# Will this change to a Trainium2 kernel pass its check?

The kernel runs 3 model parts in a row (gptneo, difft, gpt2xl) on the 8 cores of one Trainium2 chip. It is written with Tile and Bass and kept as a source tree under src/, which a build step joins into one file. The check builds it, runs it in the instruction-level simulator with the race detector on, and compares the outputs with a reference. The source before the change passes.

## The change

~~~diff
--- a/src/gptneo/ffn.py
+++ b/src/gptneo/ffn.py
@@ -8,25 +8,30 @@
 UP = M // 2
 def hidden(k, g):
     return (k.m.hid0, k.m.hid1, k.m.hid2)[g]
-def up(k, at, n, g, j):
-    m, s, pe, act = k.m, k.s, k.pe, k.act
+def up(k, at, n, g, j, i):
+    if i == 0:
+        at["up", g] = n
+        n += 1
+    m, s, pe, act, slot = k.m, k.s, k.pe, k.act, at["up", g]
     h = hT(k, g)
     nt = len(GROUPS[g])
     w = nt * 128
-    b = n % G
-    if j == 0:
+    b = slot % G
+    if i == 0 and j == 0:
         pe.wait_ge(getattr(s, f"ag_h{g}"), 16)
-    if g == 0 and j == 0:
-        landed(pe, k, J["up0"])
-        landed(pe, k, J["up1"])
-    pe.wait_ge(s.gfree[b], n // G)
-    for i in range(2):
-        col = (2 * j + i) * 128
-        out = k.bank[b][:, i * w : i * w + w].rearrange("p (r t) -> p r t", r=8)
-        for c in range(C):
-            last = pe.matmul(out, m.up[:, c, col : col + 128], h[:, :, c, :], start=c == 0, stop=c == C - 1)
+        if g == 0:
+            landed(pe, k, J["up0"])
+            landed(pe, k, J["up1"])
+    if i == 0:
+        pe.wait_ge(s.gfree[b], slot // G)
+    col = (2 * j + i) * 128
+    out = k.bank[b][:, i * w : i * w + w].rearrange("p (r t) -> p r t", r=8)
+    for c in range(C):
+        last = pe.matmul(out, m.up[:, c, col : col + 128], h[:, :, c, :], start=c == 0, stop=c == C - 1)
+    if i == 0:
+        return n
     last.then_inc(s.gfull[b], 1)
-    act.wait_ge(s.gfull[b], n // G + 1)
+    act.wait_ge(s.gfull[b], slot // G + 1)
     for i in range(2):
         c = 2 * j + i
         last = act.activation(
@@ -35,8 +40,7 @@
             func=ACT.Gelu_apprx_tanh, bias=m.vc1[:, B_UP + c : B_UP + c + 1],
         )
     last.then_inc(s.gfree[b], 1)
-    at["up", g] = n
-    return n + 1
+    return n
 def down(k, at, n, x, u):
     m, s, pe = k.m, k.s, k.pe
     i, cb = u // 4, u % 4
--- a/src/schedule.py
+++ b/src/schedule.py
@@ -69,12 +69,13 @@
         n = go(k, at, n, *steps)
     return n
 def feed(k, at, n):
-    up, down = (lambda g, j: (ffn.up, g, j)), (lambda g, u: (ffn.down, g, u))
+    half, down = (lambda g, j, i: (ffn.up, g, j, i)), (lambda g, u: (ffn.down, g, u))
+    up = lambda g, *js: [half(g, j, i) for j in js for i in range(2)]
     n = go(
-        k, at, n, (attn.scores, 4), up(0, 0), (attn.weights, 4), (exchange.attn_fold, 1), (attn.mix, 4), (exchange.attn_centre, 1), (oproj.tile, 4),
-        (load, lambda k, end: dplan.attention_loads(k, end) + xplan.query_loads(k, end), ("o", 4)), (exchange.attn_norm, 1, True), up(0, 1), up(0, 2),
-        (exchange.attn_fold, 2), up(0, 3), (exchange.attn_centre, 2), up(1, 0), (exchange.attn_norm, 2, True),
-        *(up(1, j) for j in range(1, 4)), *(up(2, j) for j in range(4)),
+        k, at, n, (attn.scores, 4), *up(0, 0), (attn.weights, 4), (attn.mix, 4), half(0, 1, 0), (exchange.attn_fold, 1), (oproj.tile, 4),
+        (load, lambda k, end: dplan.attention_loads(k, end) + xplan.query_loads(k, end), ("o", 4)), (exchange.attn_centre, 1), half(0, 1, 1),
+        (exchange.attn_norm, 1, True), *up(0, 2), (exchange.attn_fold, 2), half(0, 3, 0), (exchange.attn_centre, 2), half(0, 3, 1),
+        (exchange.attn_norm, 2, True), *up(1, *range(4)), *up(2, *range(4)),
         (load, dplan.gate_loads, ("up", 2)),
     )
     q, kk = 0, 1
@@ -90,8 +91,8 @@
     up, down = (lambda g, c: (dffn.up, g, c)), (lambda g, u: (dffn.down, g, u))
     n = go(
         k, at, n, (dqkv.heads, 1, q), (dqkv.heads, 1, kk), (dqkv.turn, 1, q), (dqkv.values, 1), (neo_out.last,), (dex.attn_fold, 0), (dqkv.turn, 1, kk),
-        (dqkv.heads, 2, q), (rows.prepare, 0, k.m.y0T[:], E["d3"]), (dattn.scores, 1), (dex.attn_norm, 0, False), (rows.publish, 0, k.m.y0T[:]),
-        (dattn.weights, 1), (dattn.turn, 1),
+        (dqkv.heads, 2, q), (rows.prepare, 0, k.m.y0T[:], E["d3"]), (dattn.scores, 1), (dattn.weights, 1), (dattn.turn, 1),
+        (dex.attn_norm, 0, False), (rows.publish, 0, k.m.y0T[:]),
         (dqkv.heads, 2, kk), (dattn.scores, 2), (dattn.mix, 1), (dqkv.turn, 2, q), (dqkv.values, 2), (load, xplan.first_keys, ("dv", 2)),
         (dattn.weights, 2), (dattn.out, 1), (doproj.tile, 1), (dattn.turn, 2), (dqkv.turn, 2, kk), (dattn.mix, 2), up(0, 0), (dattn.out, 2),
         (doproj.tile, 2), up(0, 1), (own.fetch,), (dattn.scores, 3), up(0, 2), up(0, 3), (dattn.weights, 3), (dattn.turn, 3), down(0, 0),
@@ -104,12 +105,11 @@
         (load, xplan.up_load), up(1, 2), up(1, 3), (xattn.mix,), (load, xplan.down_loads), down(1, 0), down(1, 1), down(1, 2),
         (xblocks.oproj,), *(down(1, u) for u in range(3, 6)), (xex.attn_out,), up(2, 0), (rows.arrived, 0), (dex.fold_out, 1), up(2, 1), up(2, 2),
         (rows.prepare, 1, k.m.y1T[:, :, :48], E["e1"]), (rows.publish, 1, k.m.y1T[:, :, :48]), up(2, 3), (xblocks.up,), *(down(2, u) for u in range(3)),
-        (rows.arrived, 1),
     )
 def gpt2xl(k, at, n):
     last, y2 = k.m.y1T[:, :, 48:], k.m.y2T[:]
     go(
-        k, at, n, (xblocks.down,), (dex.fold_out, 2), (rows.prepare, 2, last, E["e2"]), (rows.publish, 2, last), (xex.fold_out,),
+        k, at, n, (xblocks.down,), (rows.arrived, 1), (dex.fold_out, 2), (rows.prepare, 2, last, E["e2"]), (rows.publish, 2, last), (xex.fold_out,),
         (rows.prepare, 3, y2, E["x1"]), (rows.publish, 3, y2), (rows.arrived, 2), (rows.arrived, 3),
     )
 
~~~

## Review

The change splits ffn.up into halves and reorders steps in src/schedule.py. This read of src/schedule.py is to find how go, load and the counter n drive the steps, and which steps stand around the moved ones.

~~~text
$ cat -n src/schedule.py | sed -n '1,80p'
1	from src import layout, sections
2	from src.common import consts, own, rows, stream
3	from src.common.ctx import G
4	from src.difft import attn as dattn
5	from src.difft import exchange as dex
6	from src.difft import ffn as dffn
7	from src.difft import oproj as doproj
8	from src.difft import plan as dplan
9	from src.difft import prep as dprep
10	from src.difft import qkv as dqkv
11	from src.gpt2xl import attn as xattn
12	from src.gpt2xl import blocks as xblocks
13	from src.gpt2xl import enter as xenter
14	from src.gpt2xl import exchange as xex
15	from src.gpt2xl import keys as xkeys
16	from src.gpt2xl import plan as xplan
17	from src.gpt2xl import qkv as xqkv
18	from src.gptneo import attn, exchange, ffn, norm_in, oproj, own_in, plan, qkv
19	from src.gptneo import config as neo
20	from src.gptneo import out as neo_out
21	from src.loads import J
22	from src.order import E
23	def run(k):
24	    layout.take(k)
25	    with sections.section(k):
26	        at = {}
27	        n = front(k, at)
28	        n = feed(k, at, n)
29	        n = difft(k, at, n)
30	        gpt2xl(k, at, n)
31	        sections.finish(k)
32	    sections.store(k)
33	def go(k, at, n, *steps):
34	    for step, *args in steps:
35	        after = step(k, at, n, *args)
36	        n = n if after is None else after
37	    return n
38	def load(k, at, n, make, *slots):
39	    stream.issue(k, J, make(k, *([(k.s.gfull[at[j] % G], at[j] // G + 1)] for j in slots)))
40	def front(k, at):
41	    first, rest = plan.loads(k, consts.loads(k))
42	    stream.issue(k, J, first)
43	    k.pid = k.sp.partition_id()
44	    stream.issue(k, J, rest(dplan.small(k) + xplan.small(k)))
45	    k.act.preload_act_table_set(own.TABLE)
46	    consts.fill(k)
47	    n = go(k, at, 0, (norm_in.stats, 0))
48	    consts.build(k)
49	    n = go(k, at, n, (norm_in.scale, 0), (norm_in.turn, 0, 0), (norm_in.turn, 0, 1))
50	    for t in range(neo.T):
51	        steps = [
52	            (norm_in.stats, t + 1), (qkv.queries, t), (attn.scores, t - 1), (norm_in.scale, t + 1), (qkv.keys, t), (norm_in.turn, t + 1, 0),
53	            (attn.weights, t - 1), (qkv.values, t), (attn.mix, t - 1), (norm_in.turn, t + 1, 1), (oproj.tile, t - 1),
54	        ]
55	        steps = [s for s in steps if 0 <= s[1] < neo.T]
56	        if t == 2:
57	            steps += [(consts.vectors, i) for i in range(5)]
58	        if t == 3:
59	            steps.insert(2, (consts.settle,))
60	            steps.insert(4, (own_in.load, 0))
61	            steps.insert(8, (own_in.load, 1))
62	            steps.insert(11, (exchange.attn_fold, 0))
63	            steps.append((exchange.attn_centre, 0))
64	        if t == 4:
65	            steps = [
66	                (qkv.queries, 4), (exchange.attn_norm, 0, False), (qkv.keys, 4), (attn.scores, 3), (qkv.values, 4), (attn.weights, 3), (attn.mix, 3),
67	                (oproj.tile, 3),
68	            ]
69	        n = go(k, at, n, *steps)
70	    return n
71	def feed(k, at, n):
72	    up, down = (lambda g, j: (ffn.up, g, j)), (lambda g, u: (ffn.down, g, u))
73	    n = go(
74	        k, at, n, (attn.scores, 4), up(0, 0), (attn.weights, 4), (exchange.attn_fold, 1), (attn.mix, 4), (exchange.attn_centre, 1), (oproj.tile, 4),
75	        (load, lambda k, end: dplan.attention_loads(k, end) + xplan.query_loads(k, end), ("o", 4)), (exchange.attn_norm, 1, True), up(0, 1), up(0, 2),
76	        (exchange.attn_fold, 2), up(0, 3), (exchange.attn_centre, 2), up(1, 0), (exchange.attn_norm, 2, True),
77	        *(up(1, j) for j in range(1, 4)), *(up(2, j) for j in range(4)),
78	        (load, dplan.gate_loads, ("up", 2)),
79	    )
80	    q, kk = 0, 1
~~~

src/schedule.py lines 73-78 show the old order in feed, in which each up was whole. This read of src/gptneo/ffn.py is to find which tiles, banks and semaphores ffn.up and its consumers use.

~~~text
$ cat -n src/gptneo/ffn.py | sed -n '1,70p'
1	from src.common import exchange, rows
2	from src.common.ctx import ACT, G
3	from src.common.stream import landed
4	from src.gptneo.config import A, B_UP, C, DOWN, GROUP_OF, GROUPS, M
5	from src.gptneo.exchange import hT, send
6	from src.loads import J
7	from src.order import E
8	UP = M // 2
9	def hidden(k, g):
10	    return (k.m.hid0, k.m.hid1, k.m.hid2)[g]
11	def up(k, at, n, g, j):
12	    m, s, pe, act = k.m, k.s, k.pe, k.act
13	    h = hT(k, g)
14	    nt = len(GROUPS[g])
15	    w = nt * 128
16	    b = n % G
17	    if j == 0:
18	        pe.wait_ge(getattr(s, f"ag_h{g}"), 16)
19	    if g == 0 and j == 0:
20	        landed(pe, k, J["up0"])
21	        landed(pe, k, J["up1"])
22	    pe.wait_ge(s.gfree[b], n // G)
23	    for i in range(2):
24	        col = (2 * j + i) * 128
25	        out = k.bank[b][:, i * w : i * w + w].rearrange("p (r t) -> p r t", r=8)
26	        for c in range(C):
27	            last = pe.matmul(out, m.up[:, c, col : col + 128], h[:, :, c, :], start=c == 0, stop=c == C - 1)
28	    last.then_inc(s.gfull[b], 1)
29	    act.wait_ge(s.gfull[b], n // G + 1)
30	    for i in range(2):
31	        c = 2 * j + i
32	        last = act.activation(
33	            out=hidden(k, g)[:, c, :, :].rearrange("p t (r a) -> p r t a", a=A),
34	            in_=k.bank[b][:, i * w : i * w + w].rearrange("p (r t a) -> p r t a", r=8, t=nt),
35	            func=ACT.Gelu_apprx_tanh, bias=m.vc1[:, B_UP + c : B_UP + c + 1],
36	        )
37	    last.then_inc(s.gfree[b], 1)
38	    at["up", g] = n
39	    return n + 1
40	def down(k, at, n, x, u):
41	    m, s, pe = k.m, k.s, k.pe
42	    i, cb = u // 4, u % 4
43	    g = GROUP_OF[DOWN[x][i]]
44	    hid = hidden(k, g)[:, :, DOWN[x][i] - GROUPS[g][0], :]
45	    part, after = exchange.buffer(k, E[f"d{x}"])[0], exchange.free(k, E[f"d{x}"])
46	    b = n % G
47	    if u == 0:
48	        pe.wait_ge(s.gfree[at["up", g] % G], at["up", g] // G + 1)
49	    if x == 0 and u == 0:
50	        landed(pe, k, J["dn0"])
51	        landed(pe, k, J["dn1"])
52	    pe.wait_ge(s.gfree[b], n // G)
53	    for c in range(M):
54	        last = pe.matmul(k.bank[b][:], hid[:, c, :], m.dn[:, c, cb * 512 : cb * 512 + 512], start=c == 0, stop=c == M - 1)
55	    last.then_inc(s.gfull[b], 1)
56	    rows.evacuate(k, n, part[:, i, cb * 512 : cb * 512 + 512], 512, after)
57	    at["dn", x] = n
58	    if u == 4 * len(DOWN[x]) - 1:
59	        send(k, DOWN[x], E[f"d{x}"], n, getattr(s, f"a2a_d{x}"))
60	    return n + 1
~~~

src/gptneo/ffn.py lines 16-39 show that PE waits gfree, fills gfull, ACT drains gfull and frees. This read is to find G.

~~~text
$ cat -n src/common/ctx.py | sed -n '1,80p'
1	import types
2	from concourse import mybir
3	BF16, F32 = mybir.dt.bfloat16, mybir.dt.float32
4	ACT = mybir.ActivationFunctionType
5	ALU = mybir.AluOpType
6	AX = mybir.AxisListType
7	ALL = ("core_a", "core_b", "hbm")
8	CORES = 8
9	G = 4
10	EPS = 1e-05
11	class Ctx:
12	    def __init__(self, tc, ins, outs):
13	        self.tc, self.nc, self.ins, self.outs = tc, tc.nc, ins, outs
14	        self.pe, self.act, self.dve = self.nc.tensor, self.nc.scalar, self.nc.vector
15	        self.pool, self.sp = self.nc.gpsimd, self.nc.sync
16	        self.m, self.s = types.SimpleNamespace(), types.SimpleNamespace()
17	        self.bank, self.placed = [], []
~~~

The printed ffn.py lines 45 and 56 use exchange.buffer and rows for down, and src/schedule.py moves attn_fold, attn_centre and attn_norm. Which slots, engines and semaphores do those functions of src/gptneo/exchange.py use?

~~~text
$ cat -n src/gptneo/exchange.py | sed -n '1,80p'
1	from src.common import exchange, own, rows
2	from src.common.ctx import ALU
3	from src.gptneo.config import A, B_DOWN, B_M, C, D, G_M, GROUPS
4	from src.order import E, Q
5	def tokens(tiles):
6	    return slice(tiles[0] * A, (tiles[-1] + 1) * A)
7	def send(k, tiles, x, n, rx):
8	    rows.complete(k.pool, k, n)
9	    src, read = exchange.buffer(k, x)
10	    t0, nt = tiles[0], len(tiles)
11	    exchange.scatter_rows(k, src[:, :nt, :], k.m.recv[:, t0 : t0 + nt, :], rx, read, A)
12	def attn_fold(k, at, n, g):
13	    m, s = k.m, k.s
14	    e, q = E[f"o{g}"], Q[f"o{g}"]
15	    x = m.res[:, :, tokens(GROUPS[g])]
16	    if e == 0:
17	        k.pe.wait_ge(s.res, 2)
18	        k.dve.wait_ge(s.res, 2)
19	    ps = own.fold(k, e, (getattr(s, f"a2a_o{g}"), exchange.SENDERS), [m.recv[:, t, :] for t in GROUPS[g]], m.sel16, D, C, A)
20	    own.add(k, e, x, ps, x)
21	    own.sums(k, e, q, x, 128, C, mean=True)
22	def attn_centre(k, at, n, g):
23	    own.centred(k, E[f"o{g}"], Q[f"o{g}"], k.m.res[:, :, tokens(GROUPS[g])], 128, C, D)
24	def attn_norm(k, at, n, g, load):
25	    m, s = k.m, k.s
26	    e, q = E[f"o{g}"], Q[f"o{g}"]
27	    x = m.res[:, :, tokens(GROUPS[g])]
28	    w = x.shape[2]
29	    own.rstd(k, e, q, w, 128, D, True, load)
30	    h, sent = own.buffer(k, q)
31	    own.apply(k, e, q, h[:, : C * w].rearrange("p (c t) -> p c t", c=C), 128, C, m.vc1[:, G_M : G_M + C], m.vc1[:, B_M : B_M + C])
32	    bias = m.vc1[:, B_DOWN : B_DOWN + C].unsqueeze(2).to_broadcast([128, C, w])
33	    k.dve.tensor_tensor(out=x, in0=x, in1=bias, op=ALU.add).then_inc(s.res, 1)
34	    k.pool.wait_ge(s.ex_v, own.DVE * (e + 1))
35	    exchange.gather(k, h[:, : C * w], hT(k, g).rearrange("p r c t -> p r (c t)"), getattr(s, f"ag_h{g}"), sent)
36	def hT(k, g):
37	    return (k.m.hT0, k.m.hT1, k.m.hT2)[g][:]
~~~

The change in src/schedule.py moves dex.attn_norm 0 behind dattn.weights 1 and dattn.turn 1. What does src/difft/exchange.py wait on, write and increment in attn_fold, attn_norm and fold_out?

~~~text
$ cat -n src/difft/exchange.py | sed -n '1,80p'
1	from src.common import exchange, own, rows
2	from src.difft.config import A, C, D, G_A, G_M, GROUPS
3	from src.gptneo import out as neo_out
4	from src.order import E, Q
5	def tokens(g):
6	    return slice((GROUPS[g][0] + 1) * A, (GROUPS[g][-1] + 2) * A)
7	def hT(k, g):
8	    return (k.m.d_h0, k.m.d_h1, k.m.d_h2)[g][:]
9	def recv(k, g):
10	    return [k.m.d_recv[:, i + 1, :] for i in GROUPS[g]]
11	def send(k, g, x, n, rx):
12	    rows.complete(k.pool, k, n)
13	    src, read = exchange.buffer(k, x)
14	    t0, nt = GROUPS[g][0] + 1, len(GROUPS[g])
15	    exchange.scatter_rows(k, src[:, :nt, :D], k.m.d_recv[:, t0 : t0 + nt, :], rx, read, A)
16	def sums(k, name, x, gain):
17	    own.gained(k, E[name], x, 128, C, k.m.vc2[:, gain : gain + C])
18	    own.sums(k, E[name], Q[name], x, 128, C, mean=False)
19	def normed(k, g, name, w, rx, load):
20	    e, q = E[name], Q[name]
21	    own.rstd(k, e, q, w, 128, D, False, load)
22	    h, sent = own.buffer(k, q)
23	    own.scaled(k, e, q, q - Q["d0"] + 1, h[:, : C * w].rearrange("p (c t) -> p c t", c=C), 128, C)
24	    k.pool.wait_ge(k.s.ex_v, own.DVE * (e + 1))
25	    exchange.gather(k, h[:, : C * w], hT(k, g).rearrange("p r c t -> p r (c t)"), rx, sent)
26	def enter_fold(k, at, n, g):
27	    neo_out.fold(k, g)
28	    sums(k, f"d{g}", k.m.y0T[:, :C, tokens(g)], G_A)
29	def enter_norm(k, at, n, g, load):
30	    normed(k, g, f"d{g}", A * len(GROUPS[g]), getattr(k.s, f"ag_i{g}"), load)
31	def attn_fold(k, at, n, g):
32	    m, s = k.m, k.s
33	    e, tok = E[f"p{g}"], tokens(g)
34	    x = m.res[:, :C, tok]
35	    ps = own.fold(k, e, (getattr(s, f"a2a_p{g}"), exchange.SENDERS), recv(k, g), m.sel16, D, C, A)
36	    own.add(k, e, x, ps, m.y0T[:, :C, tok])
37	    sums(k, f"p{g}", x, G_M)
38	def attn_norm(k, at, n, g, load):
39	    normed(k, g, f"p{g}", A * len(GROUPS[g]), getattr(k.s, f"ag_f{g}"), load)
40	def fold_out(k, at, n, g):
41	    m, s = k.m, k.s
42	    e = E[f"e{g}"]
43	    t0, t1 = GROUPS[g][0] * A, (GROUPS[g][-1] + 1) * A
44	    ps = own.fold(k, e, (getattr(s, f"a2a_e{g}"), exchange.SENDERS), recv(k, g), m.sel16, D, C, A, alone=True)
45	    own.add(k, e, m.y1T[:, :, t0:t1], ps, m.res[:, :C, tokens(g)], alone=True)
~~~

The change in src/schedule.py moves dattn.weights 1 and dattn.turn 1 ahead of dex.attn_norm 0. Which slots, tiles and semaphores do scores, weights and turn in src/difft/attn.py use?

~~~text
$ cat -n src/difft/attn.py | sed -n '1,80p'
1	from src.common.ctx import ACT, ALU, AX, BF16, G
2	from src.difft.config import E, GROUP_OF, H, SCALE, V
3	from src.difft.plan import double, single
4	SMALL = {"mx": (0, 2), "nm": (2, 4), "rs": (4, 6), "ri": (6, 8), "co": (8, 10), "ss": (10, 11), "ln": (11, 12), "rstd": (12, 13)}
5	def stats(k, i):
6	    t = double(k, "d_st", i)
7	    return lambda name: t[:, SMALL[name][0] : SMALL[name][1]]
8	def scores(k, at, n, i):
9	    m, s, pe, act, dve = k.m, k.s, k.pe, k.act, k.dve
10	    w = (i + 1) * 128
11	    p, st, q, q0 = double(k, "d_p", i), stats(k, i), single(k, "d_q", i), i * 128 if i else 0
12	    pe.wait_ge(s.rt_v, 4 * (GROUP_OF[i] + 1))
13	    pe.wait_ge(s.ds_x, 2 * i)
14	    for hh in range(H):
15	        out = k.bank[4 + hh]
16	        pe.matmul(out[:, :w], q[:, hh, q0 : q0 + 128], m.d_k[:, hh, :w], start=True, stop=False)
17	        pe.matmul(out[:, w - 128 : w], m.identb[:], m.maskd[:], start=False, stop=True).then_inc(s.ds_pe, 1)
18	    for hh in range(H):
19	        dve.wait_ge(s.ds_pe, 2 * i + 1 + hh)
20	        dve.reduce_max(out=st("mx")[:, hh : hh + 1], in_=k.bank[4 + hh][:, :w], axis=AX.X).then_inc(s.ds_v, 1)
21	    dve.wait_ge(s.ds_v, 3 * i + 2)
22	    dve.tensor_scalar(out=st("nm"), in0=st("mx"), scalar1=-SCALE, scalar2=None, op0=ALU.mult).then_inc(s.ds_v, 1)
23	    act.wait_ge(s.ds_v, 3 * i + 3)
24	    if i >= 2:
25	        act.wait_ge(s.dw_pe, i - 1)
26	    for hh in range(H):
27	        act.activation(
28	            out=p[:, hh, :w], in_=k.bank[4 + hh][:, :w], func=ACT.Exp, scale=SCALE, bias=st("nm")[:, hh : hh + 1], accum_out=st("rs")[:, hh : hh + 1]
29	        ).then_inc(s.ds_x, 1)
30	def weights(k, at, n, i):
31	    m, s, dve = k.m, k.s, k.dve
32	    w = (i + 1) * 128
33	    p, st = double(k, "d_p", i), stats(k, i)
34	    dve.wait_ge(s.ds_x, 2 * i + 2)
35	    dve.reciprocal(out=st("ri"), in_=st("rs")).then_inc(s.ds_w, 1)
36	    dve.wait_ge(s.ds_w, 4 * i + 1)
37	    dve.tensor_tensor(out=st("co"), in0=st("ri"), in1=m.cutv[:], op=ALU.mult).then_inc(s.ds_w, 1)
38	    dve.wait_ge(s.ds_w, 4 * i + 2)
39	    dve.tensor_scalar(out=p[:, 0, :w], in0=p[:, 0, :w], scalar1=st("co")[:, 0:1], scalar2=None, op0=ALU.mult).then_inc(s.ds_w, 1)
40	    dve.wait_ge(s.ds_w, 4 * i + 3)
41	    dve.scalar_tensor_tensor(out=p[:, 1, :w], in0=p[:, 1, :w], scalar=st("co")[:, 1:2], in1=p[:, 0, :w], op0=ALU.mult, op1=ALU.add).then_inc(s.ds_w, 1)
42	def turn(k, at, n, i):
43	    m, s, pe, dve = k.m, k.s, k.pe, k.dve
44	    p, dst = double(k, "d_p", i), single(k, "d_pT", i)
45	    pT = k.bank[6][:].bitcast(BF16)
46	    pe.wait_ge(s.ds_w, 4 * i + 4)
47	    pe.wait_ge(s.dw_v, i)
48	    for j in range(i + 1):
49	        last = pe.transpose(pT[:, j * 128 : j * 128 + 128], p[:, 1, j * 128 : j * 128 + 128], m.identb[:])
50	    last.then_inc(s.dw_pe, 1)
51	    dve.wait_ge(s.dw_pe, i + 1)
52	    if i:
53	        mix_1 = at["dm", i - 1]
54	        dve.wait_ge(s.gfull[mix_1 % G], mix_1 // G + 1)
55	    dve.tensor_copy(out=dst[:, : i + 1, :].rearrange("p j q -> p (j q)"), in_=pT[:, : (i + 1) * 128]).then_inc(s.dw_v, 1)
56	def mix(k, at, n, i):
57	    at["dm", i] = n
58	    nv = at["dv", GROUP_OF[i]]
59	    m, s, pe, act, dve = k.m, k.s, k.pe, k.act, k.dve
60	    b = n % G
61	    src, st = single(k, "d_pT", i), stats(k, i)
62	    pe.wait_ge(s.dw_v, i + 1)
63	    pe.wait_ge(s.gfree[nv % G], nv // G + 1)
64	    pe.wait_ge(s.gfree[b], n // G)
65	    out = k.bank[b][:, :V]
66	    for j in range(i + 1):
67	        last = pe.matmul(out, src[:, j, :], m.d_v[:, j, :], start=j == 0, stop=j == i)
68	    last.then_inc(s.gfull[b], 1)
69	    act.wait_ge(s.gfull[b], n // G + 1)
70	    act.wait_ge(s.dm_a, 3 * i)
71	    act.activation(out=single(k, "d_sq", i)[:], in_=out, func=ACT.Square, accum_out=st("ss")).then_inc(s.dm_a, 1)
72	    act.wait_ge(s.dm_a, 3 * i + 1)
73	    act.activation(out=st("ln"), in_=st("ss"), func=ACT.Ln, scale=1.0 / V, bias=m.eps[:, 0:1]).then_inc(s.dm_a, 1)
74	    act.wait_ge(s.dm_a, 3 * i + 2)
75	    if i:
76	        mix_1 = at["dm", i - 1]
77	        act.wait_ge(s.gfree[mix_1 % G], mix_1 // G + 1)
78	    act.activation(out=st("rstd"), in_=st("ln"), func=ACT.Exp, scale=-0.5).then_inc(s.dm_a, 1)
79	    dve.wait_ge(s.dm_a, 3 * i + 3)
80	    dve.scalar_tensor_tensor(
~~~

ctx.py line 9 gives G = 4 rotating banks; the difft lines and the gptneo lines show that the exchanges run through own functions and ex_v counts. Which banks and semaphores does src/common/own.py use?

~~~text
$ cat -n src/common/own.py | sed -n '1,80p'
1	from src.common.chunks import chunk
2	from src.common.ctx import ACT, ALU, AX
3	PE, DVE, NORM = 3, 10, 3
4	TABLE = "natural_log_exp_and_others"
5	def fetch(k, at, n):
6	    k.act.preload_act_table_set(TABLE)
7	def buffer(k, q):
8	    h, sent = ((k.m.hown0, k.s.txh0), (k.m.hown1, k.s.txh1))[q % 2]
9	    if q >= 2:
10	        k.dve.wait_ge(sent, 16 * (q // 2))
11	    return h, sent
12	def fold(k, e, rx, parts, sel, width, chunks, a, alone=False):
13	    p = width // chunks
14	    pe, s = k.pe, k.s
15	    pe.wait_ge(*rx)
16	    if e:
17	        pe.wait_ge(s.ex_v, DVE * e - 3)
18	    n = len(parts)
19	    out = k.bank[7][:p, : chunks * n * a].rearrange("p (c t) -> p c t", c=chunks)
20	    for t, rows in enumerate(parts):
21	        for c in range(chunks):
22	            last = pe.matmul(out[:, c, t * a : t * a + a], chunk(rows, width, c), sel, start=True, stop=True)
23	    last.then_inc(s.ex_pe, PE if alone else 1)
24	    return out
25	def add(k, e, out, psum, res, alone=False):
26	    k.dve.wait_ge(k.s.ex_pe, PE * e + 1)
27	    k.dve.tensor_tensor(out=out, in0=res, in1=psum, op=ALU.add).then_inc(k.s.ex_v, DVE if alone else 1)
28	def shaped(t, p, chunks, n):
29	    return t[:p, : chunks * n].rearrange("p (c t) -> p c t", c=chunks)
30	def totals(k, count, p, lo, hi):
31	    k.pe.wait_ge(k.s.ex_v, count[1])
32	    k.pe.matmul(k.bank[7][:p, lo:hi], k.m.ones[:p, :p], k.m.ex_st[:p, lo:hi], start=True, stop=True).then_inc(k.s.ex_pe, count[0])
33	def sums(k, e, q, x, p, chunks, mean):
34	    s, act, dve, m = k.s, k.act, k.dve, k.m
35	    n = x.shape[2]
36	    src = x
37	    if not mean:
38	        src = shaped(m.ex_sq, p, chunks, n)
39	        act.wait_ge(s.ex_v, DVE * e + 1)
40	        act.activation(out=src, in_=x, func=ACT.Square).then_inc(s.ex_a, 1)
41	        dve.wait_ge(s.ex_a, NORM * q + 1)
42	    dve.wait_ge(s.ex_v, DVE * e + 1)
43	    dve.tensor_reduce(out=m.ex_st[:p, :n], in_=src.rearrange("p c t -> p t c"), axis=AX.X, op=ALU.add).then_inc(s.ex_v, 1)
44	def centred(k, e, q, x, p, chunks, width):
45	    s, act, dve, m = k.s, k.act, k.dve, k.m
46	    n = x.shape[2]
47	    ta, sq = shaped(m.ex_ta, p, chunks, n), shaped(m.ex_sq, p, chunks, n)
48	    totals(k, (1, DVE * e + 2), p, 0, n)
49	    dve.wait_ge(s.ex_pe, PE * e + 2)
50	    dve.tensor_scalar(out=m.ex_mm[:p, :n], in0=k.bank[7][:p, :n], scalar1=1.0 / width, scalar2=None, op0=ALU.mult).then_inc(s.ex_v, 1)
51	    dve.wait_ge(s.ex_v, DVE * e + 3)
52	    dve.tensor_tensor(out=ta, in0=x, in1=m.ex_mm[:p, :n].unsqueeze(1).to_broadcast([p, chunks, n]), op=ALU.subtract).then_inc(s.ex_v, 1)
53	    act.wait_ge(s.ex_v, DVE * e + 4)
54	    act.activation(out=sq, in_=ta, func=ACT.Square).then_inc(s.ex_a, 1)
55	    dve.wait_ge(s.ex_a, NORM * q + 1)
56	    dve.tensor_reduce(out=m.ex_st[:p, :n], in_=sq.rearrange("p c t -> p t c"), axis=AX.X, op=ALU.add).then_inc(s.ex_v, 1)
57	def rstd(k, e, q, n, p, width, mean, load):
58	    s, act, m = k.s, k.act, k.m
59	    totals(k, (1, DVE * e + 5) if mean else (2, DVE * e + 2), p, 0, n)
60	    if load:
61	        fetch(k, None, None)
62	    act.wait_ge(s.ex_pe, PE * e + 3)
63	    act.activation(out=m.ex_ln[:p, :n], in_=k.bank[7][:p, :n], func=ACT.Ln, scale=1.0 / width, bias=m.eps[:p, 0:1]).then_inc(s.ex_a, 1)
64	    act.wait_ge(s.ex_a, NORM * q + 2)
65	    act.activation(out=m.ex_rs[:p, :n], in_=m.ex_ln[:p, :n], func=ACT.Exp, scale=-0.5).then_inc(s.ex_a, 1)
66	def gained(k, e, x, p, chunks, gain):
67	    n = x.shape[2]
68	    ta = shaped(k.m.ex_ta, p, chunks, n)
69	    k.pool.wait_ge(k.s.ex_v, DVE * e + 1)
70	    k.pool.tensor_tensor(out=ta, in0=x, in1=gain.unsqueeze(2).to_broadcast([p, chunks, n]), op=ALU.mult).then_inc(k.s.ex_g, 1)
71	def apply(k, e, q, h, p, chunks, gain, bias):
72	    s, dve, m = k.s, k.dve, k.m
73	    n = h.shape[2]
74	    over_t = lambda ap: ap.unsqueeze(2).to_broadcast([p, chunks, n])
75	    ta, tb = shaped(m.ex_ta, p, chunks, n), shaped(m.ex_sq, p, chunks, n)
76	    dve.wait_ge(s.ex_a, NORM * q + 3)
77	    dve.tensor_tensor(out=tb, in0=ta, in1=m.ex_rs[:p, :n].unsqueeze(1).to_broadcast([p, chunks, n]), op=ALU.mult).then_inc(s.ex_v, 2)
78	    dve.wait_ge(s.ex_v, DVE * e + 7)
79	    dve.tensor_tensor(out=ta, in0=tb, in1=over_t(gain), op=ALU.mult).then_inc(s.ex_v, 1)
80	    dve.wait_ge(s.ex_v, DVE * e + 8)
~~~

src/common/own.py line 19 puts fold in bank 7. This search asks how many slots src/gptneo/oproj.py takes per tile, as half(0,1,0) holds one across it.

~~~text
$ grep -rnE . src/gptneo/oproj.py
1:from src.common import exchange, rows
2:from src.common.ctx import G
3:from src.common.stream import landed
4:from src.gptneo.config import GROUP_OF, GROUPS, H
5:from src.gptneo.exchange import send
6:from src.loads import J
7:from src.order import E
8:def tile(k, at, n, t):
9:    m, s, pe = k.m, k.s, k.pe
10:    g, nmix = GROUP_OF[t], at["mix", t]
11:    part = exchange.buffer(k, E[f"o{g}"])[0][:, t - GROUPS[g][0], :]
12:    after = exchange.free(k, E[f"o{g}"])
13:    mix = (m.mix0, m.mix1)[t % 2]
14:    pe.wait_ge(s.gfree[nmix % G], nmix // G + 1)
15:    if t == 0:
16:        landed(pe, k, J["wo"])
17:    for cb in range(4):
18:        b = (n + cb) % G
19:        pe.wait_ge(s.gfree[b], (n + cb) // G)
20:        for hh in range(H):
21:            last = pe.matmul(k.bank[b][:], mix[:, hh, :], m.wo[:, hh, cb * 512 : cb * 512 + 512], start=hh == 0, stop=hh == H - 1)
22:        last.then_inc(s.gfull[b], 1)
23:        rows.evacuate(k, n + cb, part[:, cb * 512 : cb * 512 + 512], 512, after)
24:    at["o", t] = n + 3
25:    if t == GROUPS[g][-1]:
26:        send(k, GROUPS[g], E[f"o{g}"], n + 3, getattr(s, f"a2a_o{g}"))
27:    return n + 4
~~~

Lines 17-27 of src/gptneo/oproj.py take four slots per tile, and attn_fold in src/gptneo/exchange.py (lines 12-21) returns no n. One hazard is thus that the fourth oproj slot has the bank of the open half. How does src/sections.py set the program order?

~~~text
$ grep -rnE . src/sections.py
1:from concourse import mybir
2:from src.common import arena
3:from src.common.ctx import BF16
4:PARTS = ((0, 0, 5, 2048), (1, 0, 3, 1536), (1, 3, 4, 1536))
5:def section(k):
6:    s = k.s
7:    k.rows = [k.nc.dram_tensor(f"rows{j}", [8, 16 * (hi - lo), w], BF16) for j, (_, lo, hi, w) in enumerate(PARTS)]
8:    k.rows.append(k.nc.dram_tensor("rows3", [8, 6, 1600], BF16))
9:    done = {(getattr(s, f"y{j}"), 1): [t[:, :, :]] for j, t in enumerate(k.rows)}
10:    done[s.fin, 4] = arena.everything(k)
11:    return k.tc.tile_critical(name="layers", done=done)
12:def finish(k):
13:    s = k.s
14:    for sem, uses in ((s.tx0, 8), (s.tx1, 7), (s.txh0, 5), (s.txh1, 5), (s.txy, 4), (s.txx, 1)):
15:        k.pool.wait_ge(sem, 16 * uses)
16:    for eng in (k.pe, k.act, k.dve, k.pool):
17:        eng.nop().then_inc(s.fin, 1)
18:def store(k):
19:    with k.tc.manual_schedule(engines={mybir.EngineType.SP}):
20:        for (o, lo, hi, _), src in zip(PARTS, k.rows):
21:            for t in range(lo, hi):
22:                rows = k.outs[o][t * 128 : t * 128 + 128, :].rearrange("(s a) d -> s a d", s=8)
23:                k.sp.dma_start(out=rows, in_=src[:, (t - lo) * 16 : (t - lo) * 16 + 16, :], max_dma_last_dim=2048)
24:        k.sp.dma_start(out=k.outs[2].rearrange("(s a) d -> s a d", s=8), in_=k.rows[3][:, :, :])
~~~

This search asks for the complete list of increments of gfree and of allocations or clears, which decide whether a count can run ahead.

~~~text
$ grep -rnE 'then_inc\((k\.)?s\.gfree|then_inc\(.*gfree|clear|alloc_semaphore\(f"g' src
src/gptneo/norm_in.py:53:    last.then_inc(s.gfree[b], 1)
src/gptneo/attn.py:74:    act.activation(out=out[:].rearrange("p h e -> p (h e)"), in_=k.bank[b][:, : H * 128], func=ACT.Copy).then_inc(s.gfree[b], 1)
src/gptneo/ffn.py:37:    last.then_inc(s.gfree[b], 1)
src/gptneo/qkv.py:36:    ).then_inc(s.gfree[n % G], 1)
src/gptneo/qkv.py:50:    dve.tensor_copy(out=m.v[:, t, :], in_=k.bank[b][:, : H * E]).then_inc(s.gfree[b], 1)
src/common/rows.py:15:    ins.then_inc(k.s.gfree[b], 1)
src/common/rows.py:39:        last.then_inc(s.gfree[b], 1)
src/common/sems.py:26:    k.s.gfull = [k.tc.alloc_semaphore(f"gfull{b}") for b in range(G)]
src/common/sems.py:27:    k.s.gfree = [k.tc.alloc_semaphore(f"gfree{b}") for b in range(G)]
src/difft/attn.py:82:    ).then_inc(s.gfree[b], 1)
src/difft/attn.py:100:    dve.tensor_copy(out=mixT[:].rearrange("p h q -> p (h q)"), in_=bank[:E, : H * 128]).then_inc(s.gfree[b], 1)
src/difft/ffn.py:38:    ).then_inc(s.gfree[b], 1)
src/difft/qkv.py:31:    last.then_inc(s.gfree[b], 1)
src/difft/qkv.py:56:    dve.tensor_copy(out=m.d_v[:, t0 : t0 + nt, :].rearrange("p t e -> p (t e)"), in_=k.bank[b][:, : nt * V]).then_inc(s.gfree[b], 1)
src/difft/qkv.py:79:    dve.tensor_tensor(out=t2, in0=swapped, in1=over_h(1), op=ALU.mult).then_inc(s.gfree[r], 1)
src/difft/prep.py:13:    k.act.activation(out=m.lame[:], in_=k.bank[b][:, :2], func=ACT.Exp).then_inc(s.gfree[b], 1)
src/gpt2xl/enter.py:55:        dve.tensor_tensor(out=m.x_ta[:P], in0=ps, in1=cols(G_A + 8 * half, 8, B), op=ALU.mult).then_inc(s.gfree[b], 1)
src/gpt2xl/enter.py:62:    ).then_inc(s.gfree[b], 1)
src/gpt2xl/qkv.py:23:    ).then_inc(s.gfree[b], 1)
src/gpt2xl/blocks.py:47:    ).then_inc(s.gfree[b], 1)
src/gpt2xl/keys.py:21:    copy(out=m.x_k[:, u * 8 : u * 8 + 8, :].rearrange("p i s -> p (i s)"), in_=bank[:]).then_inc(s.gfree[b], 1)
~~~

The deadlock hazard rests on PE executing its stream in the order of issue. This search asks which pages of docs speak of program order on an engine or of reordering in critical sections.

~~~text
$ grep -rnE 'in.order|reorder|program order|tile_critical' docs
(library or docs, not printed)
~~~

docs/trainium-docs/programming-models/02-tile.md, lines 118-140, describes critical bodies, and sections.py line 11 opens one for the layers. What does that page say on the order of instructions inside the body?

~~~text
$ cat -n docs/trainium-docs/programming-models/02-tile.md | sed -n '112,165p'
(library or docs, not printed)
~~~

A question for the check is whether the open slot across oproj.tile 4 blocks PE.

## Verdict

1. ffn.up is split into two halves that may stand apart, and several steps move. Before, both halves were issued with the ACT drain at once (ffn.py lines 23-37), so no slot of ffn.up stayed open across another step.
2. Now half(0, 1, 0) takes slot N and returns N+1, without an increment of gfull. exchange.attn_fold 1 returns no n (gptneo/exchange.py lines 12-21). oproj.tile 4 takes slots N+1 to N+4 (oproj.py lines 17-19 and 27). With G = 4 (ctx.py line 9), slot N+4 has the bank of slot N.
3. There PE waits gfree[b] >= N//4 + 1. The earlier slots of that bank give N//4, as each slot read adds one (norm_in.py 53, qkv.py 36 and 50, attn.py 74, rows.py 15). The missing one comes from the Gelu of slot N, which waits gfull for the matmuls of half(0, 1, 1), behind oproj.tile 4 on PE. go issues the steps in the order listed (schedule.py lines 33-37). This is a deadlock, and it weighs most.
4. half(0, 3, 0) stays open across attn_centre 2, which uses bank 7 (own.py line 32) and no slot: closed.
5. difft attn_norm 0 behind turn 1: its totals wait for ex_v from attn_fold, ahead on DVE; turn 1 uses bank 6: closed.

Forecast: deadlock.

## The check

~~~text
tile_stack_gptneo_difft_gpt2xl.py: 41 modules, 1818 lines
E   concourse.bass_interp.DeadlockException: Deadlock detected!
Core 0 deadlocked waiting for Sem179 (gfull2), sem=10 is_ge 12 in I-1644
Core 0 deadlocked waiting for Sem183 (gfree2), sem=10 is_ge 11 in I-1634
Core 0 deadlocked waiting for Sem179 (gfull2), sem=10 is_ge 12 in I-1638
Core 0 deadlocked waiting for Sem108 (ex_pe), sem=4 is_ge 5 in I-1687
Core 0 deadlocked waiting for Sem183 (gfree2), sem=10 is_ge 12 in I-1641
(cores stuck: [0, 1, 2, 3, 4, 5, 6, 7]; every core's waits and its program are in check.log)
1 failed
~~~

## Finding the cause

The check stopped in a run deadlock on gfull2 and gfree2 at count 10, with waits for 11 and 12. This search asks which semaphores and counts I-1634, I-1638, I-1641, I-1644 and I-1687 wait for.

~~~text
$ grep -rnE 'I-(1634|1638|1641|1644|1687)\b' check.log
18: Core 0 deadlocked waiting for Sem179 (gfull2), sem=10 is_ge 12 in instruction I-1644
19: Core 0 deadlocked waiting for Sem183 (gfree2), sem=10 is_ge 11 in instruction I-1634
20: Core 0 deadlocked waiting for Sem179 (gfull2), sem=10 is_ge 12 in instruction I-1638
21: Core 0 deadlocked waiting for Sem108 (ex_pe), sem=4 is_ge 5 in instruction I-1687
22: Core 0 deadlocked waiting for Sem183 (gfree2), sem=10 is_ge 12 in instruction I-1641
1829: Core 7 deadlocked waiting for Sem179 (gfull2), sem=10 is_ge 12 in instruction I-1644
1830: Core 7 deadlocked waiting for Sem183 (gfree2), sem=10 is_ge 11 in instruction I-1634
1831: Core 7 deadlocked waiting for Sem179 (gfull2), sem=10 is_ge 12 in instruction I-1638
1832: Core 7 deadlocked waiting for Sem108 (ex_pe), sem=4 is_ge 5 in instruction I-1687
1833: Core 7 deadlocked waiting for Sem183 (gfree2), sem=10 is_ge 12 in instruction I-1641
3582: Core 5 deadlocked waiting for Sem179 (gfull2), sem=10 is_ge 12 in instruction I-1644
3583: Core 5 deadlocked waiting for Sem183 (gfree2), sem=10 is_ge 11 in instruction I-1634
3584: Core 5 deadlocked waiting for Sem179 (gfull2), sem=10 is_ge 12 in instruction I-1638
3585: Core 5 deadlocked waiting for Sem108 (ex_pe), sem=4 is_ge 5 in instruction I-1687
3586: Core 5 deadlocked waiting for Sem183 (gfree2), sem=10 is_ge 12 in instruction I-1641
4615: Core 6 deadlocked waiting for Sem179 (gfull2), sem=10 is_ge 12 in instruction I-1644
4616: Core 6 deadlocked waiting for Sem183 (gfree2), sem=10 is_ge 11 in instruction I-1634
4617: Core 6 deadlocked waiting for Sem179 (gfull2), sem=10 is_ge 12 in instruction I-1638
4618: Core 6 deadlocked waiting for Sem108 (ex_pe), sem=4 is_ge 5 in instruction I-1687
4619: Core 6 deadlocked waiting for Sem183 (gfree2), sem=10 is_ge 12 in instruction I-1641
(80 lines in all)
~~~

The check message names waits on gfree2 and gfull2, and src/ now holds the changed order. This read asks how the lines of feed stand in the changed src/schedule.py.

~~~text
$ cat -n src/schedule.py | sed -n '71,81p'
71	def feed(k, at, n):
72	    half, down = (lambda g, j, i: (ffn.up, g, j, i)), (lambda g, u: (ffn.down, g, u))
73	    up = lambda g, *js: [half(g, j, i) for j in js for i in range(2)]
74	    n = go(
75	        k, at, n, (attn.scores, 4), *up(0, 0), (attn.weights, 4), (attn.mix, 4), half(0, 1, 0), (exchange.attn_fold, 1), (oproj.tile, 4),
76	        (load, lambda k, end: dplan.attention_loads(k, end) + xplan.query_loads(k, end), ("o", 4)), (exchange.attn_centre, 1), half(0, 1, 1),
77	        (exchange.attn_norm, 1, True), *up(0, 2), (exchange.attn_fold, 2), half(0, 3, 0), (exchange.attn_centre, 2), half(0, 3, 1),
78	        (exchange.attn_norm, 2, True), *up(1, *range(4)), *up(2, *range(4)),
79	        (load, dplan.gate_loads, ("up", 2)),
80	    )
81	    q, kk = 0, 1
~~~

By their semaphores and counts, I-1634 belongs to PE, I-1638 to ACT, I-1641 to Pool, I-1644 to SP and I-1687 to DVE. The question for this run is whether the kernel passes with half(0, 1, 0) behind oproj.tile 4.

The run stops with PE in I-1634, at the slot of oproj.tile 4 in bank 2, waiting for gfree2 >= 11 at 10. src/schedule.py line 75 of the change puts half(0, 1, 0) before oproj.tile 4 and line 76 puts half(0, 1, 1) behind it. The half takes a slot of bank 2, and the four slots of oproj.tile (oproj.py lines 17-19) end in the same bank, as G is 4. The eleventh increment of gfree2 belongs to the Gelu of the open slot, which needs the eleventh gfull2; that comes with half(0, 1, 1), behind I-1634 on PE. ACT in I-1638 waits for gfull2 >= 12, which needs the increments of the blocked matmul and of half(0, 1, 1); Pool waits behind ACT, and SP and DVE wait for PE.

~~~diff
--- a/src/schedule.py
+++ b/src/schedule.py
@@ -72,8 +72,8 @@
     half, down = (lambda g, j, i: (ffn.up, g, j, i)), (lambda g, u: (ffn.down, g, u))
     up = lambda g, *js: [half(g, j, i) for j in js for i in range(2)]
     n = go(
-        k, at, n, (attn.scores, 4), *up(0, 0), (attn.weights, 4), (attn.mix, 4), half(0, 1, 0), (exchange.attn_fold, 1), (oproj.tile, 4),
-        (load, lambda k, end: dplan.attention_loads(k, end) + xplan.query_loads(k, end), ("o", 4)), (exchange.attn_centre, 1), half(0, 1, 1),
+        k, at, n, (attn.scores, 4), *up(0, 0), (attn.weights, 4), (attn.mix, 4), (exchange.attn_fold, 1), (oproj.tile, 4),
+        (load, lambda k, end: dplan.attention_loads(k, end) + xplan.query_loads(k, end), ("o", 4)), half(0, 1, 0), (exchange.attn_centre, 1), half(0, 1, 1),
         (exchange.attn_norm, 1, True), *up(0, 2), (exchange.attn_fold, 2), half(0, 3, 0), (exchange.attn_centre, 2), half(0, 3, 1),
         (exchange.attn_norm, 2, True), *up(1, *range(4)), *up(2, *range(4)),
         (load, dplan.gate_loads, ("up", 2)),
~~~

The kernel likely passes. oproj.tile 4 closes its four slots before the half opens one, and attn_centre 1 between the halves uses bank 7 and no rotating slot, so PE should reach half(0, 1, 1) and ACT should free the bank.

~~~text
tile_stack_gptneo_difft_gpt2xl.py: 41 modules, 1818 lines
Relative error of output 0 in the simulator: 4.185e-03
Relative error of output 1 in the simulator: 6.020e-03
Relative error of output 2 in the simulator: 7.295e-03
1 passed
~~~

## Why

In src/schedule.py the change put half(0, 1, 0) before oproj.tile 4 and half(0, 1, 1) behind it. The first half takes a rotating bank slot without incrementing gfull. oproj.tile takes four more slots, and G is 4, so its last one needs the same bank. In the failed run this wait of PE, I-1634, asks for gfree2 >= 11 at count 10. The missing increment belongs to the Gelu in src/gptneo/ffn.py, which waits for the gfull2 increment of half(0, 1, 1), queued behind I-1634 on PE. Moving only half(0, 1, 0), to stand behind oproj.tile 4 and the load, made the check pass.

In these runs, an ffn.up slot still unfilled when PE reached its bank's next turn deadlocked, while orders that filled it and issued its Gelu before that turn passed.

Read before the verdict: src/schedule.py:1-80, src/gptneo/ffn.py:1-70, src/common/ctx.py:1-80, src/gptneo/exchange.py:1-80, src/difft/exchange.py:1-80, src/difft/attn.py:1-80, src/common/own.py:1-80, docs/trainium-docs/programming-models/02-tile.md:112-165.
